# Will this change to a Trainium2 kernel pass its check?

The kernel runs 3 model parts in a row (falcon, hunyuan, whisper) on the 8 cores of one Trainium2 chip. It is written with Tile and Bass and kept as a source tree under src/, which a build step joins into one file. The check builds it, runs it in the instruction-level simulator with the race detector on, and compares the outputs with a reference. The source before the change passes.

## The change

~~~diff
--- a/src/common/pipeline.py
+++ b/src/common/pipeline.py
@@ -79,9 +79,9 @@
             if n == 0 or t % per_load == 0:
                 s.ready(load)
             views = [load.view]
-            for out, a, b, started in sums(load, t):
-                mm = nc.tensor.matmul(out, lhsT=a, rhs=b, start=t == 0 and not started, stop=t == last_tile)
-                views += [out, a]
+            for out, a, b, opens, closes in sums(load, t):
+                mm = nc.tensor.matmul(out, lhsT=a, rhs=b, start=t == 0 and opens, stop=t == last_tile and closes)
+                views += [out, a, b]
             at = s.step("pe", mm, *views)
             if t % per_load == per_load - 1:
                 s.used_up(load, at)
--- a/src/falcon/mlp.py
+++ b/src/falcon/mlp.py
@@ -37,7 +37,7 @@
     ps = kept["f.dn"]
     begin = [(ps[:, 1, c], *env.rows.pair("f.down", 128, slice(at + c.start, at + c.stop))) for c in cuts] if first == 0 else []
     def sums(load, t):
-        return [(ps[:, who, c], hid[:, t, 1 - who, :], load[:, t % k, c], who == 1) for who in range(2) for c in cuts]
+        return [(ps[:, who, c], hid[:, t, 1 - who, :], load[:, t % k, c], who == 0, True) for who in range(2) for c in cuts]
     def empty(s, step):
         part = kept["f.part"] = env.tile(f"f.part{n}", [128, width], BF)
         s.wait(nc.scalar, "pe", step)
--- a/src/hunyuan/mlp.py
+++ b/src/hunyuan/mlp.py
@@ -24,28 +24,45 @@
         bias=lambda t: cols["b_up"][:, t : t + 1],
         refills=lambda t: t % 2,
     )
-def down(env, i):
+def down(env, i, first=0, last=C.FT):
     nc, kept = env.nc, env.kept
-    hid, gate, x2, c = kept["h.hid"], kept["h.m5"], kept["h.x2"], PASSES[i]
+    hid, mod, c = kept["h.hid"], kept["h.mod"], PASSES[i]
+    tiles = range(c.start // 128, c.stop // 128)
+    if first == 0:
+        kept["h.dn"] = env.bank("h.dn", [128, 4, 256], F32)
+    ps = kept["h.dn"]
+    def sums(load, t):
+        tokens = hid[:, t, :, :].rearrange("p w t -> p (w t)")
+        return [(ps[:, d, 0 : 2 * C.N], load[:, t % 8, 128 * d : 128 * d + 128], tokens, d % 2 == 0, d % 2 == 1 or d == len(tiles) - 1) for d in range(len(tiles))]
+    def empty(s, step):
+        part = kept[f"h.part{i}"] = env.tile(f"h.part{i}", [128, len(tiles), C.N], BF)
+        ff = kept[f"h.ff{i}"] = env.tile(f"h.ff{i}", [128, len(tiles), C.N], F32)
+        s.wait(nc.scalar, "pe", step)
+        s.wait(nc.vector, "pe", step)
+        for d, k in enumerate(tiles):
+            gate, bias = mod[:, 4, k : k + 1], mod[:, 5, k : k + 1]
+            theirs, mine = ps[:, d, C.N : 2 * C.N], ps[:, d, 0 : C.N]
+            if d < 2:
+                s.step("act", nc.scalar.activation(out=part[:, d, :], in_=theirs, func=ACT.Identity, scale=gate), part, ps, gate)
+                s.step("act", nc.scalar.activation(out=ff[:, d, :], in_=mine, func=ACT.Identity, scale=gate, bias=bias), ff, ps, gate)
+            else:
+                s.step("dve", nc.vector.tensor_scalar(out=part[:, d, :], in0=theirs, scalar1=gate, scalar2=None, op0=ALU.mult), part, ps, gate)
+                s.step("dve", nc.vector.tensor_scalar(out=ff[:, d, :], in0=mine, scalar1=gate, scalar2=bias, op0=ALU.mult, op1=ALU.add), ff, ps, gate)
+    contract(env, kept["h.w_down"][i], 8, range(first, last), C.FT - 1, [], sums, lambda t: int(t % 8 == 7), empty if last == C.FT else None)
+    if last == C.FT:
+        got = kept[f"h.got{i}"] = env.tile(f"h.got{i}", [128, len(tiles), C.N], BF)
+        swap_with_pair(env, got[:], kept[f"h.part{i}"][:])
+def finish(env, i):
+    nc, kept, c = env.nc, env.kept, PASSES[i]
     width = c.stop - c.start
-    ps = env.bank("h.dn", [C.N, 2, 512], F32)
-    begin = [(ps[:, 1, 0:width], *env.rows.pair("h.down", C.N, c))]
-    def sums(load, t):
-        return [(ps[:, who, 0:width], hid[:, t, 1 - who, :], load[:, t % 8, :], who == 1) for who in range(2)]
-    part = env.tile("h.part", [C.N, width], BF)
-    ff = env.tile("h.ff", [C.N, width], F32)
-    def empty(s, step):
-        s.wait(nc.vector, "pe", step)
-        s.step("dve", nc.vector.tensor_tensor(out=part[:], in0=ps[:, 0, 0:width], in1=gate[:, c], op=ALU.mult), part, ps, gate)
-        s.step("dve", nc.vector.tensor_tensor(out=ff[:], in0=ps[:, 1, 0:width], in1=gate[:, c], op=ALU.mult), ff, ps, gate)
-    contract(env, kept["h.w_down"][i], 8, range(C.FT), C.FT - 1, begin, sums, lambda t: int(t % 8 == 7), empty)
-    got = env.tile(f"h.got{i}", [C.N, width], BF)
-    swap_with_pair(env, got[:], part[:])
-    nc.vector.tensor_tensor(out=x2[:, c], in0=ff[:], in1=x2[:, c], op=ALU.add)
-    y1 = env.kept.setdefault("h.y1", [])
+    total = env.tile("h.sumT", [128, width // 128, C.N], BF)
+    nc.vector.tensor_tensor(out=total[:], in0=kept[f"h.ff{i}"][:], in1=kept[f"h.got{i}"][:], op=ALU.add)
+    ps = env.bank("h.yt", [C.N, width], BF)
+    for d in range(width // 128):
+        nc.tensor.transpose(out=ps[:, 128 * d : 128 * d + 128], in_=total[:, d, :], identity=env.consts.ident[:])
+    y1 = kept.setdefault("h.y1", [])
     if i < 2:
-        whole = env.tile(f"h.y1{i}", [C.N, width if i == 0 else C.D - c.start], BF)
+        whole = kept["h.y1whole"] = env.tile(f"h.y1{i}", [C.N, width if i == 0 else C.D - c.start], BF)
         y1 += [whole] if i == 0 else [whole[:, 0:width], whole[:, width:]]
-        env.kept["h.y1whole"] = whole
-    nc.vector.tensor_tensor(out=y1[i][:], in0=x2[:, c], in1=got[:], op=ALU.add)
+    nc.vector.tensor_tensor(out=y1[i][:], in0=ps[:], in1=kept["h.x2"][:, c], op=ALU.add)
 
--- a/src/hunyuan/mod.py
+++ b/src/hunyuan/mod.py
@@ -30,24 +30,24 @@
 def fetch(env):
     nc, kept = env.nc, env.kept
     flat = kept["h.modwhole"][:, :].flatten()
-    rows = kept["h.modrows"] = env.tile("h.modrows", [4 * C.KT, 128], F32)
-    for i, j in enumerate((0, 1, 3, 4)):
+    rows = kept["h.modrows"] = env.tile("h.modrows", [5 * C.KT, 128], F32)
+    for i, j in enumerate((0, 1, 3, 4, 5)):
         env.stream.fill(rows[C.KT * i : C.KT * i + C.KT, :], flat[C.D * j : C.D * j + C.D].rearrange("(k p) -> k p", p=128))
 def gates(env):
     nc, kept = env.nc, env.kept
     flat = kept["h.modwhole"][:, :].flatten()
-    for key, j in (("h.m2", 2), ("h.m5", 5)):
-        gate = kept[key] = env.tile(key, [C.N, C.D], F32)
-        src = flat[C.D * j : C.D * j + C.D].rearrange("(a d) -> a d", a=1)
-        env.stream.fill(gate[:], src.to_broadcast([C.N, C.D]))
+    gate = kept["h.m2"] = env.tile("h.m2", [C.N, C.D], F32)
+    src = flat[C.D * 2 : C.D * 3].rearrange("(a d) -> a d", a=1)
+    env.stream.fill(gate[:], src.to_broadcast([C.N, C.D]))
 def columns(env):
     nc, kept = env.nc, env.kept
     rows = kept["h.modrows"]
-    ps = env.bank("h.vps", [128, 4 * C.KT], F32)
-    nc.tensor.transpose(out=ps[:], in_=rows[:], identity=env.consts.identf[: 4 * C.KT, : 4 * C.KT])
-    cols = env.tile("h.modcols", [128, 4, C.KT], F32)
-    nc.vector.tensor_copy(out=cols[:].rearrange("p a k -> p (a k)"), in_=ps[:])
+    ps = env.bank("h.vps", [128, 5 * C.KT], F32)
+    nc.tensor.transpose(out=ps[:], in_=rows[:], identity=env.consts.identf[: 5 * C.KT, : 5 * C.KT])
+    cols = env.tile("h.modcols", [128, 6, C.KT], F32)
+    nc.vector.tensor_copy(out=cols[:, 0:5, :].rearrange("p a k -> p (a k)"), in_=ps[:])
     for i in (1, 3):
         nc.vector.tensor_scalar(out=cols[:, i, :], in0=cols[:, i, :], scalar1=1.0, scalar2=None, op0=ALU.add)
+    nc.vector.tensor_tensor(out=cols[:, 5, :], in0=cols[:, 4, :], in1=kept["h.cols"]["b_down"], op=ALU.mult)
     kept["h.mod"] = cols
 
--- a/src/hunyuan/plan.py
+++ b/src/hunyuan/plan.py
@@ -10,9 +10,8 @@
     Buf("h.bmod", 2112, "f.norm2", "f.norm2"),
     Buf("h.modrow", 4224, "f.norm2", "f.up"),
     Buf("h.modrows", 512, "f.up", "h.norm"),
-    Buf("h.modcols", 192, "f.up", "h.norm2"),
+    Buf("h.modcols", 288, "f.up", "h.end"),
     Buf("h.m2", 4 * C.D, "h.attn", "h.out"),
-    Buf("h.m5", 4 * C.D, "h.attn", "h.end"),
     Buf("h.mem", 4096, "f.out", "f.out"),
     Buf("h.memT", 4096, "f.out", "f.norm2"),
     Buf("h.ck", 1024, "f.norm2", "h.cross"),
@@ -49,9 +48,10 @@
     Buf("h.x2", 4 * C.D, "h.co", "h.end"),
     Buf("h.h2T", 2 * C.KT * C.N * 2, "h.out", "h.up"),
     Buf("h.hid", C.FT * 2 * C.N * 2, "h.up", "h.down"),
-    Buf("h.part", 1024, "h.down", "h.end", bufs=2),
-    *(Buf(f"h.got{i}", 1024, "h.norm2", "h.end") for i in range(4)),
-    Buf("h.ff", 2048, "h.down", "h.end", bufs=2),
+    *(Buf(f"h.part{i}", 768, "h.down", "h.end") for i in range(3)),
+    *(Buf(f"h.got{i}", 768, "h.norm2", "h.end") for i in range(3)),
+    *(Buf(f"h.ff{i}", 1536, "h.down", "h.end") for i in range(3)),
+    Buf("h.sumT", 768, "h.down", "h.end", bufs=2),
     *(Buf(f"h.y1{i}", size, "h.down", "w.cross") for i, size in enumerate((1024, 2 * C.D - 1024))),
 ]
 BANKS = [
@@ -78,5 +78,6 @@
     Bank("h.cpv", 0, bufs=2),
     Bank("h.up", 0, bufs=4),
     Bank("h.dn", 0, banks=2, bufs=2),
+    Bank("h.yt", 4, bufs=2),
 ]
 
--- a/src/hunyuan/prepare.py
+++ b/src/hunyuan/prepare.py
@@ -6,6 +6,7 @@
     cols = Columns(env, "h")
     cols.add("cond", ins["hunyuan_cond"].rearrange("a d -> (a d)"))
     cols.add("b_up", ins["hunyuan_b_up"])
+    cols.add("b_down", ins["hunyuan_b_down"])
     for g in ("g_qn", "g_kn", "g_cqn", "g_ckn"):
         cols.add(g, ins[f"hunyuan_{g}"], width=C.HD)
     cols = env.kept["h.cols"] = cols.build()
@@ -16,6 +17,6 @@
     b = lambda n: ins[f"hunyuan_b_{n}"]
     env.rows.add("h.qkv", b("q"), b("k"), b("v"))
     env.rows.add("h.ckv", b("ck"), b("cv"))
-    for n in ("o", "cq", "co", "down"):
+    for n in ("o", "cq", "co"):
         env.rows.add(f"h.{n}", b(n))
 
--- a/src/schedule.py
+++ b/src/schedule.py
@@ -158,10 +158,16 @@
         w_attn.load_cross(env)
         w_mlp.load(env)
     with pe_order(env, DVE_):
-        for i in range(3):
-            h_mlp.down(env, i)
-            if i != 1:
-                w_layer.take(env, i // 2)
+        h_mlp.down(env, 0)
+        h_mlp.down(env, 1, 0, 20)
+        h_mlp.finish(env, 0)
+        w_layer.take(env, 0)
+        h_mlp.down(env, 1, 20)
+        h_mlp.down(env, 2, 0, 20)
+        h_mlp.finish(env, 1)
+        h_mlp.down(env, 2, 20)
+        h_mlp.finish(env, 2)
+        w_layer.take(env, 1)
         w_layer.begin(env)
     w_layer.run(env)
 
~~~

## Review

The change rewrites the start and stop flags in the loop of src/common/pipeline.py near line 79 and calls down in parts from src/schedule.py. How do contract and its semaphore steps work around that loop, and what do they keep between two calls?

~~~text
$ cat -n src/common/pipeline.py | sed -n '1,80p'
1	from src.common.types import ACT
2	class Section:
3	    def __init__(self, env):
4	        self.env = env
5	        if "sems" not in env.kept:
6	            env.kept["sems"] = {e: env.tc.alloc_semaphore(f"{e}_steps") for e in ("pe", "act", "dve")}
7	        self.sems = env.kept["sems"]
8	        self.steps = dict.fromkeys(self.sems, 0)
9	        self.loads = {}
10	        self.used = {}
11	        self.owed = 0
12	        self.done, self.last = {}, {}
13	    def __enter__(self):
14	        self.critical = self.env.tc.tile_critical(done=self.done)
15	        self.critical.__enter__()
16	        return self
17	    def __exit__(self, *error):
18	        if error[0] is None:
19	            for tile, at in self.last.values():
20	                for sem, count in at.items():
21	                    self.done.setdefault((sem, count), []).append(tile)
22	        return self.critical.__exit__(*error)
23	    def touch(self, sem, count, *views):
24	        for view in views:
25	            tile = view.tensor.ap()
26	            self.last.setdefault(view.tensor.name, (tile, {}))[1][sem] = count
27	    def step(self, engine, instruction, *views):
28	        instruction.then_inc(self.sems[engine], 1)
29	        self.steps[engine] += 1
30	        self.touch(self.sems[engine], self.steps[engine], *views)
31	        return self.steps[engine]
32	    def wait(self, engine, other, step):
33	        if step > 0:
34	            engine.wait_ge(self.sems[other], step)
35	    def ready(self, load):
36	        if load.section is self:
37	            self.env.nc.tensor.wait_ge(self.env.stream.loaded[load.slot], load.count)
38	    def used_up(self, load, step):
39	        self.used[load.slot] = step
40	        self.env.stream.release(load)
41	    def refill(self, count=1):
42	        stream, sync = self.env.stream, self.env.nc.sync
43	        self.owed += count
44	        while self.owed and (load := stream.next_load()):
45	            self.owed -= 1
46	            self.wait(sync, "pe", self.used.get(load.slot, 0))
47	            for where, src in load.parts:
48	                sync.dma_start(out=where(load.view), in_=src).then_inc(stream.loaded[load.slot], 16)
49	                self.loads[load.slot] = self.loads.get(load.slot, 0) + 16
50	            load.section, load.count = self, self.loads[load.slot]
51	            self.touch(stream.loaded[load.slot], load.count, load.view)
52	def expand(env, loads, banks, tiles, per_load, lhsT, rhs, out, func, bias, refills):
53	    nc = env.nc
54	    with Section(env) as s:
55	        for t in tiles:
56	            load = loads[t // per_load]
57	            if t % per_load == 0:
58	                s.ready(load)
59	            n = t - tiles[0]
60	            ps = banks[n % len(banks)]
61	            s.wait(nc.tensor, "act", n - len(banks) + 1)
62	            pairs = [(lhsT(load, t, k), r) for k, r in enumerate(rhs)]
63	            for k, (a, b) in enumerate(pairs):
64	                mm = nc.tensor.matmul(ps, lhsT=a, rhs=b, start=k == 0, stop=k == len(pairs) - 1)
65	            at = s.step("pe", mm, load.view, *rhs)
66	            if t % per_load == per_load - 1:
67	                s.used_up(load, at)
68	            s.wait(nc.scalar, "pe", at)
69	            s.step("act", nc.scalar.activation(out=out(t), in_=ps, func=func, bias=bias(t)), ps, out(t), bias(t))
70	            s.refill(refills(t))
71	def contract(env, loads, per_load, tiles, last_tile, begin, sums, refills, finish=None):
72	    nc = env.nc
73	    with Section(env) as s:
74	        for out, a, b in begin:
75	            nc.tensor.matmul(out, lhsT=a, rhs=b, start=True, stop=False)
76	            s.touch(s.sems["pe"], 1, out, a, b)
77	        for n, t in enumerate(tiles):
78	            load = loads[t // per_load]
79	            if n == 0 or t % per_load == 0:
80	                s.ready(load)
~~~

The lines show that a Section counts its steps from zero, and that ready waits for a load only if that same section filled it. How does the rest of contract order the finish callback, and which release or refill closes each tile step?

~~~text
$ cat -n src/common/pipeline.py | sed -n '80,110p'
80	                s.ready(load)
81	            views = [load.view]
82	            for out, a, b, started in sums(load, t):
83	                mm = nc.tensor.matmul(out, lhsT=a, rhs=b, start=t == 0 and not started, stop=t == last_tile)
84	                views += [out, a]
85	            at = s.step("pe", mm, *views)
86	            if t % per_load == per_load - 1:
87	                s.used_up(load, at)
88	            s.refill(refills(t))
89	        if finish:
90	            finish(s, at)
~~~

The read of src/common/pipeline.py lines 1 to 80 left the callers of contract open, and the diff changes the tuple that sums returns. Which files call contract, swap_with_pair or use b_down, h.w_down, h.y1whole, h.m5 and take, and where are the constants N, FT and D?

~~~text
$ grep -rnE 'contract\(|def swap_with_pair|b_down|w_down|y1whole|h\.m5|def take|def next_load|def release|class Columns|FT = |\bN = |\bD = |\bKT = |PASSES =' src
src/hunyuan/config.py:2:N = 96
src/hunyuan/config.py:3:D = 1408
src/hunyuan/config.py:4:KT = D // 128
src/hunyuan/config.py:11:FT = FF_CORE // 128
src/hunyuan/config.py:27:    "hunyuan_w_down": ("hbm", None),
src/hunyuan/mlp.py:5:PASSES = C.CHUNKS
src/hunyuan/mlp.py:7:    up, down, plan = env.ins["hunyuan_w_up"], env.ins["hunyuan_w_down"], env.stream.plan
src/hunyuan/mlp.py:9:    env.kept["h.w_down"] = [
src/hunyuan/mlp.py:29:    hid, gate, x2, c = kept["h.hid"], kept["h.m5"], kept["h.x2"], PASSES[i]
src/hunyuan/mlp.py:41:    contract(env, kept["h.w_down"][i], 8, range(C.FT), C.FT - 1, begin, sums, lambda t: int(t % 8 == 7), empty)
src/hunyuan/mlp.py:49:        env.kept["h.y1whole"] = whole
src/hunyuan/plan.py:15:    Buf("h.m5", 4 * C.D, "h.attn", "h.end"),
src/hunyuan/mod.py:39:    for key, j in (("h.m2", 2), ("h.m5", 5)):
src/whisper/config.py:1:N = 96
src/whisper/config.py:2:D = 1280
src/whisper/config.py:3:KT = D // 128
src/whisper/config.py:10:FT = FF_CORE // 128
src/whisper/config.py:26:    "whisper_w_down": (ALL, None),
src/whisper/layer.py:10:def take(env, i):
src/whisper/layer.py:14:    from_rank0(env, x[i][:], env.kept["h.y1whole"][:, 0 : b - a])
src/whisper/mlp.py:9:    down = env.kept["w.w_down"] = env.tile("w.wdown", [128, C.FT, C.D], BF)
src/whisper/mlp.py:10:    env.stream.fill(down[:], env.ins["whisper_w_down"].rearrange("(k p) c -> p k c", p=128))
src/whisper/mlp.py:28:            nc.tensor.matmul(ps[:, c], lhsT=hidT[:, m, :], rhs=kept["w.w_down"][:, m, c], start=False, stop=m == C.FT - 1)
src/whisper/head.py:16:def take(env):
src/whisper/head.py:32:        pairs += [(kept["w.hid0"][:, m, :], kept["h.w_down"][:, m, c]) for m in range(H.FT)]
src/whisper/head.py:38:        nc.vector.tensor_tensor(out=gated[:], in0=ps[:, side], in1=kept["h.m5"][:, side], op=ALU.mult)
src/whisper/prepare.py:23:    env.rows.add("w.down", row("b_down"))
src/common/stream.py:14:    def take(self, slot, tile):
src/common/stream.py:34:    def next_load(self):
src/common/stream.py:44:    def release(self, *loads):
src/common/order.py:14:def take_some(steps, count):
src/common/vectors.py:2:class Columns:
src/common/exchange.py:18:def swap_with_pair(env, dst, src):
src/common/pipeline.py:71:def contract(env, loads, per_load, tiles, last_tile, begin, sums, refills, finish=None):
src/falcon/config.py:2:D = 2048
src/falcon/config.py:3:KT = D // 128
src/falcon/config.py:10:FT = FF_CORE // 128
src/falcon/config.py:29:    "falcon_w_down": ("hbm", None),
src/falcon/mlp.py:6:PASSES = ((0, 1024, 4), (1024, 512, 8), (1536, 512, 8))
src/falcon/mlp.py:8:    up, down, plan = env.ins["falcon_w_up"], env.ins["falcon_w_down"], env.stream.plan
(43 lines in all)
~~~

Lines 89 and 90 run the callback inside the section after the last tile. The grep shows src/whisper/head.py line 38 reading h.m5, which the diff removes. Hazards so far: that reader, PSUM start flags, weight loads and release across sections, tile slots, and order. Does src/whisper/head.py apply to this kernel?

~~~text
$ cat -n src/whisper/head.py | sed -n '1,50p'
1	from src.common.exchange import all_gather, all_to_all, from_rank0
2	from src.common.matmul import accumulate
3	from src.common.norms import from_stats
4	from src.common.types import ALU, BF, CORES, DVE_, F32
5	from src.hunyuan import config as H
6	from src.hunyuan import mlp
7	from src.whisper import config as C
8	from src.whisper.out import WITH_STATS
9	def begin(env):
10	    nc = env.nc
11	    flag = env.kept["w.flag"] = env.tile("w.flag", [C.N, 1], F32)
12	    nc.vector.memset(flag[:], 0.0)
13	    for arm in env.tc.SwitchCoreId([DVE_], n=128):
14	        if arm.logical % CORES == 0:
15	            nc.vector.memset(flag[:], 1.0)
16	def take(env):
17	    kept = env.kept
18	    h0T = kept["w.h0T"] = env.tile("w.h0T", [128, H.KT, C.N], BF)
19	    from_rank0(env, h0T[:], kept["h.h2T"][:])
20	    x2 = kept["w.x2"] = env.tile("w.x2", [C.N, C.D], F32)
21	    env.nc.gpsimd.tensor_scalar(out=x2[:], in0=kept["h.x2"][:, 0 : C.D], scalar1=kept["w.flag"][:, 0:1], scalar2=None, op0=ALU.mult)
22	def hidden(env):
23	    kept = env.kept
24	    hid = kept["w.hid0"] = env.tile("w.hid0", [128, H.FT, C.N], BF)
25	    for t in range(H.FT):
26	        mlp.hidden(env, t, hid[:, t, :], lambda k: kept["w.h0T"][:, k, :], "w.hup")
27	def outputs(env):
28	    nc, kept = env.nc, env.kept
29	    ps = env.bank("w.hdn", [C.N, C.D], F32)
30	    for c in C.CHUNKS:
31	        pairs = [env.rows.pair("h.down", C.N, c, scale=kept["w.eighth"])]
32	        pairs += [(kept["w.hid0"][:, m, :], kept["h.w_down"][:, m, c]) for m in range(H.FT)]
33	        accumulate(env, ps[:, c], pairs)
34	    part = env.tile("w.hpart", [C.N, 8, C.PART], BF)
35	    for i, engine in ((0, nc.gpsimd), (1, nc.vector)):
36	        side = slice(C.D // 2 * i, C.D // 2 * (i + 1))
37	        gated = env.tile("w.gated", [C.N, C.D // 2], F32)
38	        nc.vector.tensor_tensor(out=gated[:], in0=ps[:, side], in1=kept["h.m5"][:, side], op=ALU.mult)
39	        out = part[:, 4 * i : 4 * i + 4, :].rearrange("p s c -> p (s c)")
40	        engine.tensor_tensor(out=out, in0=gated[:], in1=kept["w.x2"][:, side], op=ALU.add)
41	    parts = kept["w.hparts"] = env.tile("w.hparts", [C.N, 8, C.PART], BF)
42	    all_to_all(env, parts[:], part[:], "R p S f -> S p R f")
43	def share(env):
44	    nc, parts = env.nc, env.kept["w.hparts"]
45	    ps = env.bank("w.hsum", [C.N, C.PART], F32)
46	    accumulate(env, ps[:], [(env.consts.ident[: C.N, : C.N], parts[:, r, :]) for r in range(8)])
47	    x = env.tile("w.xown", [C.N, C.PART], BF)
48	    nc.vector.tensor_copy(out=x[:], in_=ps[:])
49	    own = env.tile("w.own", [C.N, WITH_STATS], F32)
50	    nc.vector.bn_stats(out=own[:, C.PART :], in_=x[:])
~~~

Those lines read h.m5 and the h.down row in a function named outputs, and w.h0T in hidden; they did not show whether the kernel calls either. What does src/schedule.py, which the diff changes near line 158, import and call, and in what order around the down passes?

~~~text
$ cat -n src/schedule.py | sed -n '105,175p'
105	        f_mlp.finish(env, 0)
106	        h_norm.add(env, 0)
107	        h_norm.add(env, 1)
108	        f_mlp.down(env, 1)
109	        turn = w_mem.first_turn(env)
110	        for m in range(0, 20, 4):
111	            f_mlp.down(env, 2, m, m + 4, refill=False)
112	            next(turn, None)
113	        run_all(turn)
114	        h_mod.columns(env)
115	        f_mlp.finish(env, 1)
116	        h_norm.add(env, 2)
117	        norm = h_norm.run(env)
118	        for m in range(20, 32):
119	            f_mlp.down(env, 2, m, m + 1, refill=False)
120	            if m > 20:
121	                next(norm, None)
122	        run_all(norm)
123	        f_mlp.finish(env, 2)
124	        for i in (0, 1):
125	            run_all(w_mem.piece(env, i))
126	            w_mem.fetch(env, i + 3)
127	        with behind_sends(env, env.kept["h.hG"]):
128	            f_finish.run(env)
129	        h_mem.share(env)
130	        with behind_loads(env, env.kept["h.hG"]):
131	            env.stream.issue(4)
132	        h_qkv.run(env)
133	        env.stream.issue(2)
134	        with behind_loads(env, env.kept["h.q"][0]):
135	            f_finish.store(env)
136	        h_mod.gates(env)
137	        h_cross.operands(env)
138	        h_attn.run(env)
139	        run_all(w_mem.piece(env, 2))
140	        w_mem.fetch(env, 5)
141	        h_out.run(env)
142	        run_all(w_mem.piece(env, 3))
143	        filler = w_mem.piece(env, 4, on_act=False)
144	        h_out.turn(env)
145	        h_out.cross_q(env)
146	        env.stream.issue(6)
147	        h_cross.run(env, filler)
148	        run_all(filler)
149	        h_out.cross_out(env)
150	        filler = w_mem.piece(env, 5)
151	        take_some(filler, 3)
152	        h_out.norm2(env)
153	        run_all(filler)
154	        w_attn.operands(env)
155	        h_mlp.up(env)
156	        w_attn.load_self(env)
157	        w_out.load(env)
158	        w_attn.load_cross(env)
159	        w_mlp.load(env)
160	    with pe_order(env, DVE_):
161	        for i in range(3):
162	            h_mlp.down(env, i)
163	            if i != 1:
164	                w_layer.take(env, i // 2)
165	        w_layer.begin(env)
166	    w_layer.run(env)
~~~

The diff also replaces the load slicing user in src/hunyuan/mlp.py, and the grep pointed there for the plan of h.w_down. What shape, order and part sizes do the down loads have, and what does up write into h.hid?

~~~text
$ cat -n src/hunyuan/mlp.py | sed -n '1,52p'
1	from src.common.exchange import swap_with_pair
2	from src.common.pipeline import contract, expand
3	from src.common.types import ACT, ALU, BF, F32
4	from src.hunyuan import config as C
5	PASSES = C.CHUNKS
6	def plan_loads(env):
7	    up, down, plan = env.ins["hunyuan_w_up"], env.ins["hunyuan_w_down"], env.stream.plan
8	    env.kept["h.w_up"] = [plan([128, C.KT, 256], up[:, 256 * m : 256 * m + 256].rearrange("(k p) c -> p k c", p=128)) for m in range(C.FT // 2)]
9	    env.kept["h.w_down"] = [
10	        [plan([128, 8, c.stop - c.start], down[1024 * m : 1024 * m + 1024, c].rearrange("(k p) c -> p k c", p=128)) for m in range(C.FT // 8)]
11	        for c in PASSES
12	    ]
13	def up(env):
14	    kept = env.kept
15	    h2T, cols = kept["h.h2T"], kept["h.cols"]
16	    hid = kept["h.hid"] = env.tile("h.hid", [128, C.FT, 2, C.N], BF)
17	    banks = [env.bank("h.up", [128, 2, C.N], F32)[:] for _ in range(4)]
18	    expand(
19	        env, kept["h.w_up"], banks, range(C.FT), 2,
20	        lhsT=lambda load, t, k: load[:, k, 128 * (t % 2) : 128 * (t % 2) + 128],
21	        rhs=[h2T[:, :, k, :] for k in range(C.KT)],
22	        out=lambda t: hid[:, t, :, :],
23	        func=ACT.Gelu_apprx_tanh,
24	        bias=lambda t: cols["b_up"][:, t : t + 1],
25	        refills=lambda t: t % 2,
26	    )
27	def down(env, i):
28	    nc, kept = env.nc, env.kept
29	    hid, gate, x2, c = kept["h.hid"], kept["h.m5"], kept["h.x2"], PASSES[i]
30	    width = c.stop - c.start
31	    ps = env.bank("h.dn", [C.N, 2, 512], F32)
32	    begin = [(ps[:, 1, 0:width], *env.rows.pair("h.down", C.N, c))]
33	    def sums(load, t):
34	        return [(ps[:, who, 0:width], hid[:, t, 1 - who, :], load[:, t % 8, :], who == 1) for who in range(2)]
35	    part = env.tile("h.part", [C.N, width], BF)
36	    ff = env.tile("h.ff", [C.N, width], F32)
37	    def empty(s, step):
38	        s.wait(nc.vector, "pe", step)
39	        s.step("dve", nc.vector.tensor_tensor(out=part[:], in0=ps[:, 0, 0:width], in1=gate[:, c], op=ALU.mult), part, ps, gate)
40	        s.step("dve", nc.vector.tensor_tensor(out=ff[:], in0=ps[:, 1, 0:width], in1=gate[:, c], op=ALU.mult), ff, ps, gate)
41	    contract(env, kept["h.w_down"][i], 8, range(C.FT), C.FT - 1, begin, sums, lambda t: int(t % 8 == 7), empty)
42	    got = env.tile(f"h.got{i}", [C.N, width], BF)
43	    swap_with_pair(env, got[:], part[:])
44	    nc.vector.tensor_tensor(out=x2[:, c], in0=ff[:], in1=x2[:, c], op=ALU.add)
45	    y1 = env.kept.setdefault("h.y1", [])
46	    if i < 2:
47	        whole = env.tile(f"h.y1{i}", [C.N, width if i == 0 else C.D - c.start], BF)
48	        y1 += [whole] if i == 0 else [whole[:, 0:width], whole[:, width:]]
49	        env.kept["h.y1whole"] = whole
50	    nc.vector.tensor_tensor(out=y1[i][:], in0=x2[:, c], in1=got[:], op=ALU.add)
~~~

Lines 105 to 166 of src/schedule.py show no call to head.outputs; the imports were not shown. Each pass has loads of eight tiles, so a cut at 20 falls inside the load of tiles 16 to 23. How does src/common/stream.py, found by the grep, give out and release slots across sections?

~~~text
$ cat -n src/common/stream.py | sed -n '1,60p'
1	from collections import deque
2	from src.common.arena import Buf
3	from src.common.types import BF
4	SLOT = 8192
5	SLOTS = 8
6	MORE = 10
7	def bufs(first, last, more_from, more_until):
8	    return [Buf(f"w.slot{i}", SLOT, *((first, last) if i < SLOTS else (more_from, more_until))) for i in range(MORE)]
9	class Load:
10	    def __init__(self, shape, parts, limit):
11	        self.shape, self.parts, self.limit = shape, parts, limit
12	        self.slot = self.view = None
13	        self.section, self.count = None, 0
14	    def take(self, slot, tile):
15	        count = 1
16	        for n in self.shape[1:]:
17	            count *= n
18	        names = "abcd"[: len(self.shape) - 1]
19	        flat = tile[0 : self.shape[0], 0:count]
20	        self.slot = slot
21	        self.view = flat.rearrange(f"p ({' '.join(names)}) -> p {' '.join(names)}", **dict(zip(names, self.shape[1:])))
22	    def __getitem__(self, index):
23	        return self.view[index]
24	class Stream:
25	    def __init__(self, env):
26	        self.env = env
27	        self.tiles = {}
28	        self.loaded = [env.tc.alloc_semaphore(f"loaded{i}") for i in range(MORE)]
29	        self.free, self.pending = deque(range(MORE)), deque()
30	    def plan(self, shape, *parts, slots=SLOTS):
31	        parts = [p if isinstance(p, tuple) else (lambda view: view, p) for p in parts]
32	        self.pending.append(Load(shape, parts, slots))
33	        return self.pending[-1]
34	    def next_load(self):
35	        slots = [s for s in self.free if self.pending and s < self.pending[0].limit]
36	        if not slots:
37	            return None
38	        load, slot = self.pending.popleft(), slots[0]
39	        self.free.remove(slot)
40	        if slot not in self.tiles:
41	            self.tiles[slot] = self.env.tile(f"w.slot{slot}", [128, SLOT // 2], BF)
42	        load.take(slot, self.tiles[slot])
43	        return load
44	    def release(self, *loads):
45	        self.free.extend(load.slot for load in loads)
46	    def issue(self, count):
47	        for _ in range(count):
48	            load = self.next_load()
49	            assert load, "stream: no load or no slot"
50	            for where, src in load.parts:
51	                self.fill(where(load.view), src)
52	    def fill(self, part, src):
53	        self.env.nc.sync.dma_start(out=part, in_=src)
~~~

The stream code keeps one tile per slot; a released slot goes back to the free list, and a load filled in one section gets no wait from ready in the next. The diff also moves rows of src/hunyuan/plan.py. Which other tiles and banks are live with h.part0 to h.part2, h.cols, h.hid and bank 4?

~~~text
$ cat -n src/hunyuan/plan.py | sed -n '1,80p'
1	from src.common.arena import Bank, Buf
2	from src.hunyuan import config as C
3	STAGES = ["h.norm", "h.qkv", "h.attn", "h.out", "h.cq", "h.cross", "h.co", "h.norm2", "h.up", "h.down", "h.end"]
4	BUFS = [
5	    Buf("h.vrows", 256, "f.qkv", "f.qkv"),
6	    Buf("h.vcols", 256, "f.qkv", "h.up"),
7	    Buf("h.gain", 32, "f.qkv", "h.qkv"),
8	    Buf("h.silu", 64, "f.norm2", "f.norm2", bufs=3),
9	    Buf("h.wmod", 2 * C.KT * C.MOD, "f.attn1", "f.norm2"),
10	    Buf("h.bmod", 2112, "f.norm2", "f.norm2"),
11	    Buf("h.modrow", 4224, "f.norm2", "f.up"),
12	    Buf("h.modrows", 512, "f.up", "h.norm"),
13	    Buf("h.modcols", 192, "f.up", "h.norm2"),
14	    Buf("h.m2", 4 * C.D, "h.attn", "h.out"),
15	    Buf("h.m5", 4 * C.D, "h.attn", "h.end"),
16	    Buf("h.mem", 4096, "f.out", "f.out"),
17	    Buf("h.memT", 4096, "f.out", "f.norm2"),
18	    Buf("h.ck", 1024, "f.norm2", "h.cross"),
19	    Buf("h.cv", 712, "f.norm2", "h.cross"),
20	    Buf("h.ckG", 8192, "f.out", "h.cross"),
21	    Buf("h.cvG", 8 * 712, "f.out", "h.cross"),
22	    Buf("h.rms.sq", 1408, "f.norm2", "h.qkv", bufs=2),
23	    Buf("h.rms.ss", 64, "f.norm2", "h.qkv", bufs=3),
24	    Buf("h.rms.out", 704, "f.norm2", "h.qkv", bufs=2),
25	    Buf("h.rms2.sq", C.D, "h.cq", "h.cq", bufs=2),
26	    Buf("h.rms2.ss", 32, "h.cq", "h.cq", bufs=2),
27	    Buf("h.rms2.out", C.D // 2, "h.cq", "h.cq", bufs=2),
28	    Buf("h.ln.stats", 96, "f.down", "h.norm2", bufs=2),
29	    Buf("h.ln.mv", 32, "f.down", "h.norm2", bufs=2),
30	    Buf("h.xn", 2 * C.D, "h.norm", "h.norm2"),
31	    Buf("h.hT", C.KT * C.N * 2, "h.norm", "h.norm"),
32	    Buf("h.hG", 8 * C.KT * C.N * 2, "f.norm2", "h.qkv"),
33	    *(Buf(f"h.{n}{h}", C.T * 2, "h.norm", "h.co" if (n, h) == ("q", 0) else "h.attn") for n in "qk" for h in range(C.MINE)),
34	    Buf("h.v", 8 * C.MINE * (C.HD + 1) * 2, "h.norm", "h.attn"),
35	    *(Buf(f"h.mz{i}", 3 * C.AUG * 2, "h.norm", "h.attn") for i in range(3)),
36	    Buf("h.p", 8 * C.T, "h.attn", "h.attn", bufs=2),
37	    Buf("h.rec", 32, "h.attn", "h.cross", bufs=2),
38	    Buf("h.mix", C.QT * C.HD * 2, "h.attn", "h.attn", bufs=2),
39	    Buf("h.mixT", 8 * C.MINE * C.N * 2, "h.norm", "h.out"),
40	    Buf("h.mixG", 8 * C.MINE * C.N * 2, "h.norm", "h.out"),
41	    Buf("h.x1", 4 * C.D, "h.out", "h.co"),
42	    Buf("h.x1b", 2 * C.D, "h.out", "h.cq"),
43	    Buf("h.x1T", C.KT * C.N * 2, "h.out", "h.cq"),
44	    Buf("h.cq", C.HEADS * C.N * 2, "h.attn", "h.cross"),
45	    Buf("h.cmz0", C.HEADS * C.AUG * 2, "h.attn", "h.cross"),
46	    Buf("h.cp", 8 * C.N * 2, "h.cross", "h.cross", bufs=4),
47	    Buf("h.cmix", 2 * C.D, "h.cross", "h.co"),
48	    Buf("h.cmixT", C.KT * C.N * 2, "h.co", "h.co"),
49	    Buf("h.x2", 4 * C.D, "h.co", "h.end"),
50	    Buf("h.h2T", 2 * C.KT * C.N * 2, "h.out", "h.up"),
51	    Buf("h.hid", C.FT * 2 * C.N * 2, "h.up", "h.down"),
52	    Buf("h.part", 1024, "h.down", "h.end", bufs=2),
53	    *(Buf(f"h.got{i}", 1024, "h.norm2", "h.end") for i in range(4)),
54	    Buf("h.ff", 2048, "h.down", "h.end", bufs=2),
55	    *(Buf(f"h.y1{i}", size, "h.down", "w.cross") for i, size in enumerate((1024, 2 * C.D - 1024))),
56	]
57	BANKS = [
58	    Bank("h.vps", 0),
59	    Bank("h.mod", 4, bufs=2),
60	    Bank("h.mtr", 6, bufs=2),
61	    Bank("h.ckv", 6, bufs=2),
62	    Bank("h.ctr", 6, bufs=2),
63	    Bank("h.tr", 0, bufs=2),
64	    Bank("h.qk", 2, bufs=2),
65	    Bank("h.vv", 4, bufs=2),
66	    Bank("h.qkT", 0, bufs=2),
67	    Bank("h.sA", 4, banks=2, bufs=2),
68	    Bank("h.sC", 2, bufs=2),
69	    Bank("h.pv", 0),
70	    Bank("h.row", 1),
71	    Bank("h.mt", 1),
72	    *(Bank(f"h.o{i}", 2 + i) for i in range(3)),
73	    Bank("h.cqps", 2, bufs=2),
74	    Bank("h.cqT", 4, bufs=2),
75	    Bank("h.cA", 2, banks=2, bufs=2),
76	    Bank("h.crow", 0, banks=2),
77	    Bank("h.cC", 2, banks=2, bufs=2),
78	    Bank("h.cpv", 0, bufs=2),
79	    Bank("h.up", 0, bufs=4),
80	    Bank("h.dn", 0, banks=2, bufs=2),
~~~

The plan puts h.dn on banks 0 to 3, and h.yt on bank 4 with two buffers; h.vcols holds 256 bytes until h.up. Two d regions of 1024 bytes share a bank, and the diff sets the start flag on even d. What do the docs say start and stop do to the rest of a bank?

~~~text
$ grep -rnE 'start=|start flag|zero region|pending.zero|accumulation group|stop=|has_written|start_tensor' docs
(library or docs, not printed)
~~~

The docs say that start clears the bits of the whole bank on the 32-partition quadrants that the matmul writes, and that the simulator's group check, unless skipped, allows one open group per bank and quadrant, closed by stop, so the even-start and odd-or-last-stop flags fit, given d in order. How does tile_critical in lib treat the done map, the entry waits and the clearing of counts?

~~~text
$ grep -rnE 'tile_critical|done: |done=|critical.*(clear|wait|sem)|in_critical' lib/concourse
(library or docs, not printed)
~~~

The grep pointed to lib/concourse/tile_rust.pyi line 849 for tile_critical, without its rules. The diff now runs five sections where three ran, with act and dve steps both in the callback. What must done list for a semaphore and a tile, and when may a count be waited on or cleared?

~~~text
$ cat -n lib/concourse/tile_rust.pyi | sed -n '849,925p'
(library or docs, not printed)
~~~

The stub lines 849 to 855 give only the signature, so the done rule is still open. Sections share pe_steps, act_steps and dve_steps, and the callback now steps two engines on one ps, part and ff. What do the docs say of entry, exit, clearing and a tile listed under several counts?

~~~text
$ grep -rnE 'done=|done map|tile_critical' docs/trainium-docs/programming-models/02-tile.md
(library or docs, not printed)
~~~

The docs grep answered the part on done=: its values count from the entry of a section, sections may share a semaphore, and the body is done with a tile that stands under more than one key once every one of those values is reached. The order inside exchange.py, the arena and Columns was not opened. Does the check agree that the changed kernel passes?

## Verdict

1. The change computes the hunyuan down product transposed, cuts passes 1 and 2 at tile 20, moves gate and bias to columns and splits the evacuation between ACT and DVE.
2. PSUM flags weigh most. A d region is 256*4 = 1024 bytes, two per bank. The docs say start clears the bits of the whole bank on the quadrants written, here all of them, so start on even d with stop on odd or last d keeps one group per bank. At tile 20 no start is set, and the same h.dn tile is used. The h.yt transposes begin at bank 4; h.dn has 2*2 = 4 banks, 0 to 3. Closed.
3. Counts: pipeline.py lines 27 to 31 touch every stepped view under its own semaphore, lines 17 to 21 put these into done, and the docs count from section entry and accept several keys. ACT and DVE wait for the last PE step. Closed.
4. Loads: the load of tiles 16 to 23 is released at tile 23 only (lines 86 and 87). A load filled in an earlier section has no wait in ready; its tile is in that section's done through line 51. Closed by the docs.
5. Reader of h.m5 in src/whisper/head.py: schedule.py lines 105 to 166 show no call. Rest of the file open.
6. Halves: theirs is the second half of hid, as before. The gate column is row group 4. Closed.
7. Open: arena placement, size of h.vcols, order in swap_with_pair. They are likely sound, so the kernel likely passes.

Forecast: passes.

## The check

~~~text
tile_stack_falcon_hunyuan_whisper.py: 46 modules, 2188 lines
Relative error of output 0 in the simulator: 4.730e-03
Relative error of output 1 in the simulator: 5.089e-03
Relative error of output 2 in the simulator: 6.669e-03
1 passed
~~~

## What the pass rests on

The check passed, with relative errors of 4.730e-03, 5.089e-03 and 6.669e-03. The docs said that Tile adds no waits between the instructions of a section's body, and ACT is new as a reader of h.dn in the callback. Does the kernel still pass when the wait of ACT for the last PE step is taken away?

In the callback empty of src/hunyuan/mlp.py, ACT reads d 0 and 1 of the h.dn tile while DVE reads d 2 and above. Each engine has its own wait for the last PE step. Tile adds no waits between the instructions of the body, so the DVE wait does not hold ACT back. Without the ACT wait, the two activations per d can read the first bank while PE still adds tiles to it, which the race detector should report between the matmul writes and the ACT reads.

~~~diff
--- a/src/hunyuan/mlp.py
+++ b/src/hunyuan/mlp.py
@@ -37,7 +37,6 @@
     def empty(s, step):
         part = kept[f"h.part{i}"] = env.tile(f"h.part{i}", [128, len(tiles), C.N], BF)
         ff = kept[f"h.ff{i}"] = env.tile(f"h.ff{i}", [128, len(tiles), C.N], F32)
-        s.wait(nc.scalar, "pe", step)
         s.wait(nc.vector, "pe", step)
         for d, k in enumerate(tiles):
             gate, bias = mod[:, 4, k : k + 1], mod[:, 5, k : k + 1]
~~~

Data race: the run likely stops with a RaceCondition on the h.dn memory in PSUM, between a PE matmul write and an ACT activation read in a down pass.

~~~text
tile_stack_falcon_hunyuan_whisper.py: 46 modules, 2187 lines
E   concourse.bass_interp.WorkerRaceCondition: Worker process crashed during simulation: 1 (exit code 1), 2 (exit code 1), 3 (exit code 1), 4 (exit code 1), 5 (exit code 1), 6 (exit code 1), 7 (exit code 1), 8 (exit code 1)
E   Worker 1 raised bass_rust.PsumBankConflict: PSUM bank conflict (core 0): Activation READ(h_dn_7045) and the earlier PE WRITE(h_dn_7045) both use PSUM bank 0, partitions 0-31, and nothing orders them: the earlier instruction is PE instruction #5017 and engine Activation is only synchronized with PE instructions through #5015. Two engines may not access one 2048-byte PSUM bank within the same 32-partition quadrant at the same time, reads included and whether or not their bytes overlap (here partitions 0-127 on PE and 0-127 on Activation): the bank is one single-ported RAM per partition and the hardware does not arbitrate. On trn2 the NEFF runs to completion and NRT reports TRAINIUM_NC_ERROR_TYPE_PSUM_COLLISION (NRT_EXEC_COMPLETED_WITH_ERR, code 1004), a colliding read can return corrupted data and a colliding Activation or DVE write is mostly dropped; measured for every pairing of a PE write, an Activation read or write and a DVE read or write in one block, clean across quadrants and across banks. Order the two with a semaphore wait, or put them on different banks. (neuron-cc's sch
E   Prior Instruction I-7049 :  PE Matmult out=[dt.float32@h_dn_7045_set+256:[[1024, 128], [1, 192]]] in=[dt.bfloat16@h_hid_0_6635_set:[[4608, 128], [1, 192]], dt.bfloat16@w_slot5_0_759_set+128:[[4096, 128], [1, 128]]] start_tensor_calc=False stop_tensor_calc=False tile_size=(128, 128) tile_position=(0, 0)  layer=timed_kernel
E   Current Instruction I-7149 : ACT Activation wait:S[DMAHW2_88]>=208 out=[dt.bfloat16@h_part0_0_7146_set:[[384, 128], [1, 96]]] in=[dt.float32@h_dn_7045_set+96:[[1024, 128], [1, 96]], 0, dt.float32@h_modcols_0_3749_set+44:[[72, 128], [1, 1]], 0] func=ActivationFunctionType.Identity  update:S[act_steps]++1 layer=timed_kernel
E   Prior WRITE AP: PhysicalAccessPattern(ap=[[1024, 128], [1, 192]], offset=256, dtype=dt.float32, dynamic_ap_info=None, memref='h_dn_7045', memsetref='h_dn_7045_set', shape_register=None, bass_ap=None)
E   Current READ AP: PhysicalAccessPattern(ap=[[1024, 128], [1, 96]], offset=96, dtype=dt.float32, dynamic_ap_info=None, memref='h_dn_7045', memsetref='h_dn_7045_set', shape_register=None, bass_ap=None)
E   Prior Instruction Traceback:
E     File "test_sim_stack_falcon_hunyuan_whisper.py", line 1161, in test_tile_stack_falcon_hunyuan_whisper
E       _rtest()
E     File "test_sim_stack_falcon_hunyuan_whisper.py", line 867, in test_tile_stack_falcon_hunyuan_whisper
E       _ret = tile_stack_falcon_hunyuan_whisper_kernel(tc, ins, outs)
E     File "src/main.py:12, in tile_stack_falcon_hunyuan_whisper_kernel
E       schedule__run(env)
E     File "src/schedule.py:161, in schedule__run
E       hunyuan_mlp__down(env, 0)
E     File "src/hunyuan/mlp.py:50, in hunyuan_mlp__down
E       common_pipeline__contract(env, kept["h.w_down"][i], 8, range(first, last), hunyuan_config__FT - 1, [], sums, lambda t: int(t % 8 == 7), empty if last == hunyuan_config__FT else None)
E     File "src/common/pipeline.py:83, in common_pipeline__contract
E       mm = nc.tensor.matmul(out, lhsT=a, rhs=b, start=t == 0 and opens, stop=t == last_tile and closes)
E   Current Instruction Traceback:
E     File "test_sim_stack_falcon_hunyuan_whisper.py", line 1161, in test_tile_stack_falcon_hunyuan_whisper
E       _rtest()
E     File "test_sim_stack_falcon_hunyuan_whisper.py", line 867, in test_tile_stack_falcon_hunyuan_whisper
E       _ret = tile_stack_falcon_hunyuan_whisper_kernel(tc, ins, outs)
E     File "src/main.py:12, in tile_stack_falcon_hunyuan_whisper_kernel
E       schedule__run(env)
E     File "src/schedule.py:161, in schedule__run
E       hunyuan_mlp__down(env, 0)
E     File "src/hunyuan/mlp.py:50, in hunyuan_mlp__down
E       common_pipeline__contract(env, kept["h.w_down"][i], 8, range(first, last), hunyuan_config__FT - 1, [], sums, lambda t: int(t % 8 == 7), empty if last == hunyuan_config__FT else None)
E     File "src/common/pipeline.py:90, in common_pipeline__contract
E       finish(s, at)
E     File "src/hunyuan/mlp.py:45, in empty
E       s.step("act", nc.scalar.activation(out=part[:, d, :], in_=theirs, func=common_types__ACT.Identity, scale=gate), part, ps, gate)
E   (The other workers' errors are in this exception's `raised`, and on stderr.)
1 failed
~~~

## Why

In `empty` of src/hunyuan/mlp.py, ACT and DVE each wait on `pe_steps` for the last matmul step before they read `h.dn`, and the changed kernel passed. With only the ACT wait removed, the first down pass failed: nothing ordered the ACT read of d 0 at element offset 96 against the PE write of d 1 at offset 256, both in bank 0. The forecast named a RaceCondition; the run raised PsumBankConflict, for which the bytes need not overlap. The runs do not isolate the DVE wait, the start and stop flags, the cut at tile 20 or the slot reuse.

In the versions that passed, each engine that evacuated the hunyuan down sums first waited for the last PE step of its section; the version where ACT lacked that wait failed.

Read before the verdict: src/common/pipeline.py:1-80, src/common/pipeline.py:80-110, src/whisper/head.py:1-50, src/schedule.py:105-175, src/hunyuan/mlp.py:1-52, src/common/stream.py:1-60, src/hunyuan/plan.py:1-80, lib/concourse/tile_rust.pyi:849-925.
